# Will this change to a Trainium2 kernel pass its check?

The kernel runs 3 model parts in a row (electra, cnx2, lstm) on the 8 cores of one Trainium2 chip. It is written with Tile and Bass and kept as a source tree under src/, which a build step joins into one file. The check builds it, runs it in the instruction-level simulator with the race detector on, and compares the outputs with a reference. The source before the change passes.

## The change

~~~diff
--- a/src/common/views.py
+++ b/src/common/views.py
@@ -8,4 +8,7 @@
 def repeat(ap, count):
     dims = [list(d) for d in ap.ap]
     return bass.AP(ap.tensor, ap.offset, [dims[0], [0, count], *dims[1:]])
+def edges(ap, halo):
+    part, k, n = (list(d) for d in ap.ap)
+    return bass.AP(ap.tensor, ap.offset, [part, k, [n[0] * (n[1] - halo), 2], [n[0], halo]])
 
--- a/src/electra/layer.py
+++ b/src/electra/layer.py
@@ -1,4 +1,5 @@
 from src.cnx2 import prepare as cnx2
+from src.common.pe import spin
 from src.electra import attend, ffn, leave, loads, qkv, rows
 from src.lstm import prepare as lstm
 def run(env, s, small, behind_mix, by_pool):
@@ -18,4 +19,5 @@
     leave.turn(env, s, marks)
     cnx2.cols(env, s, 1, (2, 0))
     lstm.initial(env, s, (2, 1))
+    spin(env, s, (3, 1), 1)
 
--- a/src/electra/leave.py
+++ b/src/electra/leave.py
@@ -1,9 +1,11 @@
 from concourse import mybir
 from concourse.alu_op_type import AluOpType as Op
 from src.common.exchange import Mail
-from src.common.pe import spin, transpose
-from src.electra.config import A_ROWS, B_ROWS, HALO, KEEP, WIN
+from src.common.pe import transpose
+from src.common.views import edges, repeat, spread
+from src.electra.config import A_ROWS, B_ROWS, D, HALO, KEEP, WIN
 Act = mybir.ActivationFunctionType
+QUARTER = D // 4
 def turn(env, s, marks):
     nc, a, ident, col, pe, act, dve, xb = env.nc, env.arena, env.arena["ident"], env.arena["col_a"], s.pe, s.act, s.dve, env.arena["c_xb"]
     for k in range(4):
@@ -11,7 +13,6 @@
         ps = s.take(bank)[:, 0:WIN]
         dve.hold(nc.tensor, marks[k])
         m = pe(transpose(env, ps, a["e_nx"][0:WIN, 128 * k:128 * k + 128], ident[0:WIN, 0:WIN]))
-        spin(env, s, (3, 1), 0 if k < 3 else 3)
         if k % 2:
             pe.hold(nc.scalar, m)
             s.give(bank, act, act(nc.scalar.activation(xb[:, k, :], ps, Act.Identity, bias=col[:, 12 + k:13 + k], scale=col[:, 8 + k:9 + k])))
@@ -21,25 +22,22 @@
     act.hold(nc.vector, act.n)
     dve.hold(nc.vector, dve.n)
     s.need(nc.vector, "edge")
-    for i, edge in enumerate((slice(0, HALO), slice(WIN - HALO, WIN))):
-        dve(nc.vector.tensor_scalar(out=xb[:, 0:4, edge], in0=xb[:, 0:4, edge], scalar1=a["edge"][:, i:i + 1], scalar2=None, op0=Op.mult))
-    s.note("c_xb", (dve, dve.n))
+    rim, mask = edges(xb[:, 0:4, :], HALO), repeat(spread(a["edge"][:], HALO), 4)
+    s.note("c_xb", (dve, dve(nc.vector.tensor_tensor(out=rim, in0=rim, in1=mask, op=Op.mult))))
     s.done(pe, pe.n, "e_nx")
     s.done(act, act.n, "col_a")
     s.done(dve, dve.n, "col_a")
 class Share:
     def __init__(self, env):
-        self.env, self.mail, self.i = env, Mail(env, "e_y0"), 0
+        self.env, self.mails = env, []
     def quarter(self, s):
-        i, self.i = self.i, self.i + 1
-        a, cols = self.env.arena, slice(128 * i, 128 * i + 128)
+        a, i, mail = self.env.arena, len(self.mails), Mail(self.env, f"e_y0{len(self.mails)}")
+        self.mails.append(mail)
         s.need(self.env.nc.gpsimd, "e_y0")
-        self.mail.send(self.env, a["e_y0all"][:, :, cols], a["e_y0"][:, cols], "repeat", "R p f -> S p R f", shared=True)
-        if i == 3:
-            self.mail.close(s, ["e_y0all"], ["e_y0"])
-def store(env):
-    nc, a, y = env.nc, env.arena, env.outs[0]
-    al = a["e_y0all"]
+        mail.send(self.env, a[f"e_y0all{i}"][:], a["e_y0"][:, QUARTER * i:QUARTER * i + QUARTER], "repeat", "R p f -> S p R f", shared=True)
+        mail.close(s, [f"e_y0all{i}"], ["e_y0"])
+def store(env, i):
+    nc, al, y = env.nc, env.arena[f"e_y0all{i}"], env.outs[0][:, QUARTER * i:QUARTER * i + QUARTER]
     nc.sync.dma_start(out=y[256:640, :].rearrange("(r p) d -> p r d", p=B_ROWS), in_=al[HALO:HALO + B_ROWS, :, :])
     nc.sync.dma_start(out=y[0:256, :].rearrange("(r p) d -> p r d", p=A_ROWS), in_=al[WIN:KEEP, :, :])
 
--- a/src/electra/plan.py
+++ b/src/electra/plan.py
@@ -23,5 +23,5 @@
 ]
 ROWS = [("e_rows", (1, 6, D), BF16)]
 KEPT = [("e_y0", (KEEP, D), BF16)]
-SHARED = [("e_y0all", (KEEP, HEADS, D), BF16)]
+SHARED = [(f"e_y0all{i}", (KEEP, HEADS, D // 4), BF16) for i in range(4)]
 
--- a/src/lstm/layer.py
+++ b/src/lstm/layer.py
@@ -10,7 +10,7 @@
 from src.lstm.recur import Recurrence
 Act = mybir.ActivationFunctionType
 FILL = {
-    0: "spin 3", 1: "rows 0, columns, spin 4", 2: "rows 1, rows 2, bias, gain 0 6, spin 1", 3: "sums 0 6, gain 6 12, spin 3", 4: "0.project, spin 2, 0.flip",
+    0: "spin 3", 1: "rows 0, columns, spin 4", 2: "rows 1, bias, gain 0 6, spin 2", 3: "sums 0 6, gain 6 12, rows 2, spin 1", 4: "0.project, spin 2, 0.flip",
     5: "sums 6 12, spin 2", 6: "0.up 0 6, spin 2", 7: "0.up 6 12, spin 2", 8: "0.turn, 1.project, spin 1, 1.flip", 9: "0.down 0 1", 10: "0.down 2, 1.up 0 5",
     11: "1.up 5 12",
 }
@@ -18,7 +18,7 @@
 TAIL = """2.keep 11, 2.project, spin 1, 2.flip, 2.share_x 0, 2.share_x 1, 1.turn, 0.total, sqrt, 1.down 0 1 2, after x1_2, 1.share_parts, 0.share_out,
     2.up 0 6, 2.up 6 12, 2.finish, 2.share_parts, 1.total, after precv2, 1.share_out, spin 9, 2.total, 2.share_out"""
 RESIDUAL = {2: 0, 5: 1, 7: 2}
-STORES = {5: "e_y0all", 10: "l_y1r"}
+STORES = {**{4 + i: f"e_y0all{i}" for i in range(4)}, **{8 + t: f"l_y1r{t}" for t in range(3)}}
 class Stages:
     def __init__(self, env, s, posts, y0):
         self.env, self.s, self.posts, self.share = env, s, posts, y0
@@ -39,7 +39,7 @@
     def gain(self, a, b):
         prepare.mlp_gain(self.env, self.s, range(a, b))
     def sums(self, a, b):
-        prepare.mlp_sums(self.env, self.s, range(a, b), (2, 1))
+        prepare.mlp_sums(self.env, self.s, range(a, b), (3, 0))
     def sqrt(self):
         tables.warm(self.env, self.s, Act.Sqrt)
     def y0(self):
@@ -64,7 +64,7 @@
     for p, line in zip(posts, (posts[-1].p_mail.sent, posts[-1].o_mail.sent)):
         stores.append(line)
         s.done(line, line.n, f"l_out{p.g}")
-    s.settle(env.nc.scalar, *(p.o_mail.arrived for p in posts), y0.mail.arrived, *stores)
+    s.settle(env.nc.scalar, *(m.arrived for m in (*(p.o_mail for p in posts), *y0.mails)), *stores)
     return posts
 def step(env, s, rec, posts, i, stages):
     nc = env.nc
--- a/src/lstm/plan.py
+++ b/src/lstm/plan.py
@@ -21,6 +21,6 @@
     ("l_psend", (128, 2, H), BF16), ("l_precv", (128, 3, 8, UNITS), BF16),
     ("l_own", (128, 2, UNITS), BF16), ("l_diag", (128, 128), BF16),
 ]
-STORED = [("l_y1r", (128, 3, 768), BF16)]
+STORED = [(f"l_y1r{t}", (128, 768), BF16) for t in range(3)]
 SHARED = [(f"l_out{g}", (128, 8, UNITS), BF16) for g in range(3)]
 
--- a/src/lstm/post.py
+++ b/src/lstm/post.py
@@ -22,7 +22,7 @@
     def residual(self):
         a, g, r, row = self.a, self.g, self.r, BATCH * self.steps[0]
         rows = slice(row % 128, row % 128 + r)
-        src = a["l_y1r"][rows, row // 128, bass.ds(self.env.pid["pool"] % 4 * UNITS, UNITS)]
+        src = a[f"l_y1r{row // 128}"][rows, bass.ds(self.env.pid["pool"] % 4 * UNITS, UNITS)]
         self.s.need(self.nc.gpsimd, f"l_y1r{row // 128}")
         self.before("xo_made", self.nc.gpsimd, 2)
         if rows.start:
--- a/src/lstm/rows.py
+++ b/src/lstm/rows.py
@@ -22,11 +22,11 @@
         for k in range(3):
             mm = transpose(env, ps[:, 128 * k:128 * k + 128], a["y1t"][:, 3 * h + k, 128 * t:128 * t + 128], a["ident"][:])
         s.pe.hold(nc.scalar, s.pe(mm))
-        c = s.act(nc.scalar.activation(a["l_y1r"][:, t, 384 * h:384 * h + 384], ps[:, 0:384], Act.Copy))
+        c = s.act(nc.scalar.activation(a[f"l_y1r{t}"][:, 384 * h:384 * h + 384], ps[:, 0:384], Act.Copy))
         s.give((2, h), s.act, c)
     s.note(f"l_y1r{t}", (s.act, c))
     s.done(s.pe, s.pe.n, "y1t", "ident")
-    s.done(s.act, c, "l_y1r")
-def store(env):
-    env.nc.sync.dma_start(out=env.outs[1].rearrange("(t p) c -> p t c", p=128), in_=env.arena["l_y1r"][:])
+    s.done(s.act, c, f"l_y1r{t}")
+def store(env, t):
+    env.nc.sync.dma_start(out=env.outs[1][128 * t:128 * t + 128, :].rearrange("p (n c) -> p n c", c=256), in_=env.arena[f"l_y1r{t}"][:].rearrange("p (n c) -> p n c", c=256))
 
--- a/src/schedule.py
+++ b/src/schedule.py
@@ -34,12 +34,14 @@
                     lambda i: ((lloads.state(env), cloads.small(env, 1)), ())[i])
         pauses = [w0[1:] + thin("sp", 14, 22), w1[0:1] + w_in[1:3], w1[1:] + w_in[3:5] + thin("sp", 30, 32), w_in[5:6] + thin("sp", 22, 30), w_in[6:8] + up[0:3], []]
         cnx2.run(env, s, pauses, {p: lambda banks, g=g: lprepare.join(env, s, g, banks) for g, p in enumerate((2, 3, 4, 5))})
-        posts = lstm.run(env, s, [up[3:5], lloads.mlp_small(env) + up[5:6], up[6:8], wo[0:4], wo[4:8], md[0:1], [], md[1:3], md[3:5], md[5:6]])
+        posts = lstm.run(env, s, [up[3:5], lloads.mlp_small(env) + up[5:6], up[6:8], wo[0:4], wo[4:8], *([m] for m in md)])
         banks = [b[:] for b in env.arena.banks]
         for line in (s.pe, s.act, s.dve):
             s.done(line, line.n, *banks)
-    leave.store(env)
-    lrows.store(env)
+    for i in range(4):
+        leave.store(env, i)
+    for t in range(3):
+        lrows.store(env, t)
     for p in posts:
         p.store()
 
~~~

## Review

The diff moves the e_y0 share from one Mail to four, splits e_y0all and l_y1r into several tiles and changes STORES in src/lstm/layer.py. This look follows that hunk: how do run and step use STORES, stores, y0 and settle, and in which step does each share quarter go out?

~~~text
$ cat -n src/lstm/layer.py | sed -n '1,80p'
1	from concourse import mybir
2	from src.common import tables
3	from src.common.exchange import Mail
4	from src.common.pe import linger, spin
5	from src.electra import leave
6	from src.lstm import prepare, rows
7	from src.lstm.config import STEPS, TILES
8	from src.lstm.last import Last
9	from src.lstm.post import Post
10	from src.lstm.recur import Recurrence
11	Act = mybir.ActivationFunctionType
12	FILL = {
13	    0: "spin 3", 1: "rows 0, columns, spin 4", 2: "rows 1, rows 2, bias, gain 0 6, spin 1", 3: "sums 0 6, gain 6 12, spin 3", 4: "0.project, spin 2, 0.flip",
14	    5: "sums 6 12, spin 2", 6: "0.up 0 6, spin 2", 7: "0.up 6 12, spin 2", 8: "0.turn, 1.project, spin 1, 1.flip", 9: "0.down 0 1", 10: "0.down 2, 1.up 0 5",
15	    11: "1.up 5 12",
16	}
17	LEE = {1: "y0", 2: "y0", 3: "y0", 4: "y0", 5: "0.share_x 0", 6: "0.share_x 1", 9: "1.share_x 0", 10: "1.share_x 1", 11: "0.share_parts"}
18	TAIL = """2.keep 11, 2.project, spin 1, 2.flip, 2.share_x 0, 2.share_x 1, 1.turn, 0.total, sqrt, 1.down 0 1 2, after x1_2, 1.share_parts, 0.share_out,
19	    2.up 0 6, 2.up 6 12, 2.finish, 2.share_parts, 1.total, after precv2, 1.share_out, spin 9, 2.total, 2.share_out"""
20	RESIDUAL = {2: 0, 5: 1, 7: 2}
21	STORES = {5: "e_y0all", 10: "l_y1r"}
22	class Stages:
23	    def __init__(self, env, s, posts, y0):
24	        self.env, self.s, self.posts, self.share = env, s, posts, y0
25	    def __call__(self, names):
26	        for name, *args in (n.split() for n in names.split(",") if n.strip()):
27	            tile, _, what = name.rpartition(".")
28	            getattr(self.posts[int(tile)] if tile else self, what)(*(int(x) if x.isdigit() else x for x in args))
29	    def after(self, name):
30	        self.s.need(self.env.nc.gpsimd, name)
31	    def spin(self, n):
32	        spin(self.env, self.s, (1, 0), n)
33	    def rows(self, t):
34	        rows.turn(self.env, self.s, t)
35	    def columns(self):
36	        prepare.mlp_columns(self.env, self.s)
37	    def bias(self):
38	        prepare.mlp_bias(self.env, self.s)
39	    def gain(self, a, b):
40	        prepare.mlp_gain(self.env, self.s, range(a, b))
41	    def sums(self, a, b):
42	        prepare.mlp_sums(self.env, self.s, range(a, b), (2, 1))
43	    def sqrt(self):
44	        tables.warm(self.env, self.s, Act.Sqrt)
45	    def y0(self):
46	        self.share.quarter(self.s)
47	def run(env, s, loads):
48	    mails = {n: Mail(env, f"l_{n}") for n in ("x00", "x01", "x10", "x11", "p0", "p1", "p2", "o0", "o1", "o2")}
49	    posts = [(Last if g == 2 else Post)(env, s, g, steps, [mails[f"x{g % 2}{h}"] for h in range(2)], mails[f"p{g}"], mails[f"o{g}"]) for g, steps in enumerate(TILES)]
50	    rec, y0 = Recurrence(env, s), leave.Share(env)
51	    stages, stores = Stages(env, s, posts, y0), []
52	    env.stream.issue(s, loads[0], gate=s.board["y1_sent"][0])
53	    tables.warm(env, s, Act.Sigmoid)
54	    rows.gather(env, s, 0, 1)
55	    for i in range(STEPS):
56	        step(env, s, rec, posts, i, stages)
57	        env.stream.issue(s, loads[i + 1] if i + 1 < len(loads) else [], gate=(s.dve, rec.copied))
58	        if i in STORES:
59	            stores.append(rec.mails[i % 2].sent)
60	            s.done(stores[-1], stores[-1].n, STORES[i])
61	    rec.close()
62	    rec.mails[(STEPS - 1) % 2].arrived.hold(env.nc.vector, rec.arrived[STEPS])
63	    stages(TAIL)
64	    for p, line in zip(posts, (posts[-1].p_mail.sent, posts[-1].o_mail.sent)):
65	        stores.append(line)
66	        s.done(line, line.n, f"l_out{p.g}")
67	    s.settle(env.nc.scalar, *(p.o_mail.arrived for p in posts), y0.mail.arrived, *stores)
68	    return posts
69	def step(env, s, rec, posts, i, stages):
70	    nc = env.nc
71	    if i == 0:
72	        env.stream.hold(nc.tensor, "l_bin", "l_wback")
73	        s.need(nc.tensor, "l_start", "l_win")
74	        rec.bias(0)
75	        rec.gates_h(0, stop=False)
76	        spin(env, s, (1, 0), 6)
77	        linger(env, s, (1, 0), s.board["y1_sent"][0], 2)
78	        for h in range(2):
79	            s.need(nc.tensor, f"y1t{h}")
80	            mm = rec.gates_x(0, range(3 * h, 3 * h + 3), stop=h == 1)
~~~

Lines 58 to 60 and 67 of src/lstm/layer.py answer the first part: a store step takes rec.mails[i % 2].sent, marks a tile done with its count, and settle receives y0.mail.arrived. LEE line 17 sends the quarters in steps 1 to 4. The diff now closes every Mail in Share.quarter. Which lines define Mail, send, close, sent, arrived, settle and the release of tiles?

~~~text
$ grep -rnE 'class |def (close|send|settle|done|need|note|hold|take|give|release|recv|spin)|alloc_semaphore|Mail\(|\.sent|\.arrived' src
src/electra/leave.py:30:class Share:
src/electra/leave.py:32:        self.env, self.mail, self.i = env, Mail(env, "e_y0"), 0
src/electra/attend.py:13:    mail = Mail(env, "e_mix")
src/electra/attend.py:92:    s.note("e_mixR", (mail.arrived, b))
src/electra/attend.py:93:    s.note("e_mix_sent", (mail.sent, mail.sent.n))
src/cnx2/layer.py:7:    h_mail, y_mail = ([Mail(env, f"c_{n}{h}", renew=h == 1) for h in range(2)] for n in "hy")
src/cnx2/layer.py:8:    z_mail = Mail(env, "c_z", renew=True)
src/cnx2/layer.py:10:        env.stream.issue(s, loads[i], gate=(mail.sent, mail.sent.n))
src/cnx2/layer.py:30:        linger(env, s, (1, 0), (h_mail[0].sent, h_mail[0].sent.n), 1)
src/cnx2/layer.py:46:        linger(env, s, (3, 1), (y_mail[0].sent, y_mail[0].sent.n), 1)
src/cnx2/layer.py:51:        s.note(f"y1all{h}", (h_mail[h].arrived, m))
src/cnx2/layer.py:52:        s.note("y1_sent", (h_mail[h].sent, h_mail[h].sent.n))
src/cnx2/response.py:10:    s.note("c_sizes", (mail.arrived, mail.send(env, a["c_sizes"][:], a["c_ssq"][:, 0:MT], "repeat", "R p f -> S p R f")))
src/cnx2/conv.py:70:        s.note(f"c_hall{h}", (mails[h].arrived, m))
src/cnx2/ffn.py:48:        mail[0].sent.hold(e, mail[0].sent.n)
src/cnx2/ffn.py:49:        mail[1].sent.hold(e, mail[1].sent.n)
src/cnx2/ffn.py:69:            s.note(f"c_recv{h}", (mail[h].arrived, arrived))
src/common/arena.py:10:class Arena:
src/common/lines.py:3:class Line:
src/common/lines.py:5:        self.sem, self.step, self.n, self.name = tc.alloc_semaphore(name, fresh=fresh), step, 0, name
src/common/lines.py:11:    def hold(self, engine, mark):
src/common/lines.py:13:class Section:
src/common/lines.py:17:    def done(self, line, mark, *names):
src/common/lines.py:20:    def settle(self, engine, *keep):
src/common/lines.py:34:    def close_lines(self):
src/common/lines.py:38:    def note(self, name, *marks):
src/common/lines.py:40:    def need(self, engine, *names):
src/common/lines.py:48:    def give(self, bank, line, mark):
src/common/lines.py:50:    def take(self, bank):
src/common/stream.py:4:class Load:
src/common/stream.py:7:class Stream:
src/common/stream.py:10:        self.ring = [env.tc.alloc_semaphore(f"load{i}") for i in range(RING)]
src/common/stream.py:24:            sem = self.env.tc.alloc_semaphore(f"own{self.own}")
src/common/stream.py:39:    def hold(self, engine, *names, first=None):
src/common/waits.py:1:class Waits:
src/common/env.py:4:class Env:
src/common/exchange.py:3:class Mail:
src/common/exchange.py:6:        self.arrived = Line(env.tc, f"{name}_in", ARRIVED, fresh=True)
src/common/exchange.py:7:        env.transfers.append(self.arrived)
src/common/exchange.py:10:        self.sent = Line(env.tc, f"{self.name}_out{len(self.outs) or ''}", env.nc.gpsimd.remote_dma_broadcast_local_sem_inc)
(86 lines in all)
~~~

The grep placed Line and the Section methods in src/common/lines.py and Mail in src/common/exchange.py. This look opens src/common/lines.py: how do done, settle and close_lines treat the lines of the four new mails and the tile names given to them?

~~~text
$ cat -n src/common/lines.py | sed -n '1,60p'
1	from contextlib import contextmanager
2	from src.common.waits import Waits
3	class Line:
4	    def __init__(self, tc, name, step=1, fresh=False):
5	        self.sem, self.step, self.n, self.name = tc.alloc_semaphore(name, fresh=fresh), step, 0, name
6	        self.wait = Waits(self.sem)
7	    def __call__(self, inst):
8	        inst.then_inc(self.sem, self.step)
9	        self.n += self.step
10	        return self.n
11	    def hold(self, engine, mark):
12	        self.wait(engine, mark)
13	class Section:
14	    def __init__(self, env, done):
15	        self.env, self.done_at, self.board, self.credit, self.settled = env, done, {}, {}, set()
16	        self.pe, self.act, self.dve, self.pool = env.lines
17	    def done(self, line, mark, *names):
18	        whole = [self.env.arena[n][:] if isinstance(n, str) else self.env.arena.pair_of(n) for n in names]
19	        self.done_at.setdefault((line.sem, mark), []).extend(whole)
20	    def settle(self, engine, *keep):
21	        last, kept = {}, {line.sem.num for line in (*self.env.lines, *keep)}
22	        for line in self.env.transfers:
23	            if line.n and line.sem.num not in kept:
24	                last[line.sem.num] = (line.sem, line.n)
25	                self.settled.add(line.sem.num)
26	        for sem, mark in self.env.stream.ends():
27	            last[sem.num] = (sem, mark)
28	        for sem, mark in last.values():
29	            engine.wait_ge(sem, mark)
30	        dropped = [self.done_at.pop(key) for key in list(self.done_at) if key[0].num in last]
31	        listed = {t.tensor.name for tensors in self.done_at.values() for t in tensors}
32	        bare = {t.tensor.name: t for tensors in dropped for t in tensors if t.tensor.name not in listed}
33	        self.done_at.setdefault((self.pe.sem, self.pe.n), []).extend(bare.values())
34	    def close_lines(self):
35	        for line in (*self.env.lines, *self.env.transfers):
36	            if line.n and line.sem.num not in self.settled:
37	                self.done_at.setdefault((line.sem, line.n), [])
38	    def note(self, name, *marks):
39	        self.board[name] = marks
40	    def need(self, engine, *names):
41	        for name in names:
42	            for line, mark in self.board[name]:
43	                line.hold(engine, mark)
44	    def meet(self, *engines):
45	        for engine in engines:
46	            for line in self.env.lines:
47	                line.hold(engine, line.n)
48	    def give(self, bank, line, mark):
49	        self.credit[bank] = (line, mark)
50	    def take(self, bank):
51	        if bank in self.credit:
52	            line, mark = self.credit.pop(bank)
53	            line.hold(self.env.nc.tensor, mark)
54	        return self.env.arena.banks[bank[0]][:, bank[1], :]
55	@contextmanager
56	def section(env, name):
57	    done = {}
58	    with env.tc.tile_critical(name=name, done=done):
59	        sec = Section(env, done)
60	        yield sec
~~~

The same grep placed Mail in src/common/exchange.py at line 3, with arrived made at line 6 and sent at line 10, the latter possibly more than once. This look asks: when is sent made or renewed, what does send increment, and what does close do with the out and in tiles?

~~~text
$ cat -n src/common/exchange.py | sed -n '1,50p'
1	from src.common.lines import Line
2	ARRIVED = 16
3	class Mail:
4	    def __init__(self, env, name, renew=False):
5	        self.name, self.renew, self.outs = name, renew, []
6	        self.arrived = Line(env.tc, f"{name}_in", ARRIVED, fresh=True)
7	        env.transfers.append(self.arrived)
8	        self.own(env)
9	    def own(self, env):
10	        self.sent = Line(env.tc, f"{self.name}_out{len(self.outs) or ''}", env.nc.gpsimd.remote_dma_broadcast_local_sem_inc)
11	        self.outs.append(self.sent)
12	        env.transfers.append(self.sent)
13	    def send(self, env, dst, src, kind, pattern, shared=False, **sizes):
14	        if self.renew and self.sent.n:
15	            self.own(env)
16	        env.nc.gpsimd.remote_dma_broadcast_einops(dst, src, self.arrived.sem, self.sent.sem, sizes=sizes or None, **{kind: pattern})
17	        self.arrived.n += ARRIVED * (2 if shared else 1)
18	        self.sent.n += self.sent.step
19	        return self.arrived.n
20	    def close(self, s, dst, src):
21	        s.done(self.arrived, self.arrived.n, *dst)
22	        for sent in self.outs:
23	            s.done(sent, sent.n, *src)
24	def hello(env, s):
25	    a, mail = env.arena, Mail(env, "hello")
26	    s.need(env.nc.gpsimd, "half")
27	    mail.send(env, a["hello"][:].rearrange("p (r f) -> p r f", f=1), a["half"][0:1, 0:1], "repeat", "R p f -> S p R f")
28	    mail.close(s, ["hello"], ["half"])
~~~

Line 10 of src/common/exchange.py makes sent without fresh and line 6 makes arrived with fresh=True, only when a Mail is constructed; line 14 renews sent only with renew. Lines 20 to 33 of src/common/lines.py drop done keys of lines not kept and pass bare tiles to PE. Hazards to weigh: placement of the new tiles, sems of late mails, counts of rec.mails sent, bank (3, 0). Where are these tiles, banks and rec.mails named?

~~~text
$ grep -rnE 'e_y0|l_y1r|"c_xb"|"edge"|\(3, ?[01]\)|\(2, ?[01h]\)|self\.mails|mlp_sums|SHARED|STORED|rows\.turn' src
src/electra/layer.py:19:    cnx2.cols(env, s, 1, (2, 0))
src/electra/layer.py:20:    lstm.initial(env, s, (2, 1))
src/electra/rows.py:16:    for (rows, out), bank in zip(spread, ((2, 0), (2, 1), (3, 0), (3, 1))):
src/electra/rows.py:39:    spin(env, s, (3, 1), 2)
src/electra/rows.py:56:    linger(env, s, (3, 1), s.board["e_mix_sent"][0], 3)
src/electra/rows.py:62:    spin(env, s, (3, 1), 2)
src/electra/plan.py:25:KEPT = [("e_y0", (KEEP, D), BF16)]
src/electra/plan.py:26:SHARED = [("e_y0all", (KEEP, HEADS, D), BF16)]
src/electra/leave.py:8:    nc, a, ident, col, pe, act, dve, xb = env.nc, env.arena, env.arena["ident"], env.arena["col_a"], s.pe, s.act, s.dve, env.arena["c_xb"]
src/electra/leave.py:14:        spin(env, s, (3, 1), 0 if k < 3 else 3)
src/electra/leave.py:23:    s.need(nc.vector, "edge")
src/electra/leave.py:25:        dve(nc.vector.tensor_scalar(out=xb[:, 0:4, edge], in0=xb[:, 0:4, edge], scalar1=a["edge"][:, i:i + 1], scalar2=None, op0=Op.mult))
src/electra/leave.py:26:    s.note("c_xb", (dve, dve.n))
src/electra/leave.py:32:        self.env, self.mail, self.i = env, Mail(env, "e_y0"), 0
src/electra/leave.py:36:        s.need(self.env.nc.gpsimd, "e_y0")
src/electra/leave.py:37:        self.mail.send(self.env, a["e_y0all"][:, :, cols], a["e_y0"][:, cols], "repeat", "R p f -> S p R f", shared=True)
src/electra/leave.py:39:            self.mail.close(s, ["e_y0all"], ["e_y0"])
src/electra/leave.py:42:    al = a["e_y0all"]
src/electra/ffn.py:10:BANKS = ((3, 0), (3, 1), (1, 0), (1, 1))
src/electra/ffn.py:20:        spin(env, s, (3, 1), 0 if k < 3 else 3)
src/electra/ffn.py:63:    spin(env, s, (3, 1), 2)
src/electra/ffn.py:66:    m = pool(nc.gpsimd.tensor_tensor(out=a["e_y0"][:], in0=a["e_nx"][:], in1=vec[:, 1, :], op=Op.mult))
src/electra/ffn.py:68:    s.note("e_y0", (pool, pool(nc.gpsimd.tensor_tensor(out=a["e_y0"][:], in0=a["e_y0"][:], in1=vec[:, 2, :], op=Op.add))))
src/electra/ffn.py:72:    s.done(pool, pool.n, "e_vec", "e_bias", "e_x1", "e_nx", "e_y0")
src/electra/qkv.py:58:    s.give((3, 0), dve, m)
src/cnx2/layer.py:34:        spin(env, s, (3, 0), 2)
src/cnx2/layer.py:36:        spin(env, s, (3, 0), 2)
src/cnx2/layer.py:45:        spin(env, s, (3, 1), 3 if b == 0 else 1)
src/cnx2/layer.py:46:        linger(env, s, (3, 1), (y_mail[0].sent, y_mail[0].sent.n), 1)
src/cnx2/response.py:21:    bank, den, sc, hid = s.take((3, 1)), a["c_den"], a["c_scale"], a["c_hid"]
src/cnx2/response.py:27:    spin(env, s, (3, 0), 1)
src/cnx2/response.py:30:    s.give((3, 1), dve, m)
src/cnx2/plan.py:7:SHARED = [("c_xb", (128, KT, WIN), BF16)]
src/cnx2/conv.py:11:    s.need(nc.tensor, "c_xb", f"c_diag{b}")
src/cnx2/conv.py:17:                                      rhs=a["c_xb"][:, source(HK * h + i), j:j + OWN], start=j == 0, stop=j == TAPS - 1)
src/cnx2/conv.py:19:    s.done(s.pe, s.pe.n, f"c_diag{b}", "c_xb")
src/cnx2/conv.py:31:    total = s.take((2, 1))[:, PAD:PAD + OWN]
src/cnx2/conv.py:40:    s.give((2, 1), dve, m)
src/cnx2/conv.py:42:    squares = s.take((2, 0))[:, PAD:PAD + OWN]
src/cnx2/conv.py:55:    s.give((2, 0), act, m)
(82 lines in all)
~~~

Lines 59 and 62 of src/lstm/layer.py take counts from rec.mails and rec.arrived, built by Recurrence, which line 10 imports from src/lstm/recur.py. Those lines did not show how each sent count rises. This look asks: does Recurrence renew sent, when does it send per step, and what orders two sends on one mail?

~~~text
$ cat -n src/lstm/recur.py | sed -n '1,80p'
1	from concourse import mybir
2	from concourse.alu_op_type import AluOpType as Op
3	from src.common.arena import BF16
4	from src.common.exchange import Mail
5	from src.lstm.config import BATCH, CT, SLOTS, STEPS, V, XK, weight_slot
6	Act = mybir.ActivationFunctionType
7	G = 4 * V
8	class Recurrence:
9	    def __init__(self, env, s):
10	        self.env, self.s, self.mails = env, s, [Mail(env, f"l_h{i}", renew=True) for i in range(2)]
11	        self.arrived = {}
12	    def bank(self, i):
13	        return self.env.arena.banks[0][:, i % 2, 0:G]
14	    def gates(self, i, lhs, w, slots, start=False, stop=False):
15	        ps = self.bank(i)
16	        for c in slots:
17	            for j in range(CT):
18	                mm = self.env.nc.tensor.matmul(ps[BATCH * j:BATCH * j + BATCH, :].rearrange("p (g v) -> p g v", g=4), lhsT=lhs(c),
19	                                               rhs=w(c)[:, :, V * j:V * j + V], start=start and c == 0, stop=stop and c == slots[-1])
20	        return mm
21	    def bias(self, i):
22	        a = self.env.arena
23	        self.s.take((0, i % 2))
24	        return self.gates(i, lambda c: a["ones"][0:1, 0:BATCH], lambda c: a["l_bin"][:], [0], start=True)
25	    def gates_x(self, i, slots=range(XK), stop=False):
26	        a = self.env.arena
27	        return self.gates(i, lambda c: a["y1t"][:, c, BATCH * i:BATCH * i + BATCH], lambda c: a["l_win"][:, c, :, :], slots, stop=stop)
28	    def gates_h(self, i, stop=True):
29	        a, nc = self.env.arena, self.env.nc
30	        if i in self.arrived:
31	            self.mails[(i - 1) % 2].arrived.hold(nc.tensor, self.arrived[i])
32	        mm = self.gates(i, lambda c: a["l_hT"][:, i, BATCH * c:BATCH * c + BATCH], lambda c: a["l_wback"][:, weight_slot(c), :, :], range(SLOTS), stop=stop)
33	        self.ready = self.s.pe(mm) if stop else None
34	    def cell(self, i):
35	        s, nc, a = self.s, self.env.nc, self.env.arena
36	        ps, gc, m2 = self.bank(i), a["l_gc"], a["l_m"]
37	        iff = a["l_if"][:, i % 2, :]
38	        s.pe.hold(nc.scalar, self.ready)
39	        s.act(nc.scalar.activation(gc[:, 0:V], ps[:, 2 * V:3 * V], Act.Tanh))
40	        m = s.act(nc.scalar.activation(iff, ps[:, 0:2 * V], Act.Sigmoid))
41	        s.act.hold(nc.vector, m)
42	        self.terms = s.dve(nc.vector.tensor_tensor(out=a["l_t"][:], in0=iff, in1=gc[:], op=Op.mult))
43	        self.out_gate = s.act(nc.scalar.activation(a["l_o"][:], ps[:, 3 * V:4 * V], Act.Sigmoid))
44	        s.give((0, i % 2), s.act, self.out_gate)
45	        mail = self.mails[i % 2]
46	        mail.sent.hold(nc.vector, mail.sent.n)
47	        if i + 1 < STEPS:
48	            s.dve.hold(nc.vector, s.dve(nc.vector.tensor_tensor(out=m2[:], in0=iff, in1=gc[:], op=Op.mult)))
49	            s.dve(nc.vector.tensor_tensor(out=gc[:, V:2 * V], in0=m2[:, 0:V], in1=m2[:, V:2 * V], op=Op.add))
50	    def share(self, i):
51	        env, s, nc, a = self.env, self.s, self.env.nc, self.env.arena
52	        oT, cT = s.take((1, 1)).bitcast(BF16)[0:V, 0:128], s.take((1, 0))[0:V, 0:128]
53	        hs, mail, ident = a["l_hs"][:, i % 2, :], self.mails[i % 2], a["ident"]
54	        s.dve.hold(nc.tensor, self.terms)
55	        nc.tensor.matmul(cT, lhsT=a["l_t"][:, 0:V], rhs=ident[:], start=True, stop=False)
56	        m = s.pe(nc.tensor.matmul(cT, lhsT=a["l_t"][:, V:2 * V], rhs=ident[:], start=False, stop=True))
57	        s.act.hold(nc.tensor, self.out_gate)
58	        self.turned = s.pe(nc.tensor.transpose(oT, a["l_o"][:], ident[:]))
59	        s.pe.hold(nc.scalar, m)
60	        t = s.act(nc.scalar.activation(a["l_tc"][:], cT, Act.Tanh))
61	        s.give((1, 0), s.act, t)
62	        s.pe.hold(nc.vector, self.turned)
63	        s.act.hold(nc.vector, t)
64	        m = s.dve(nc.vector.tensor_tensor(out=hs, in0=oT, in1=a["l_tc"][:], op=Op.mult))
65	        s.give((1, 1), s.dve, m)
66	        s.dve.hold(nc.gpsimd, m)
67	        self.copied = m
68	        dst = a["l_hT"][:, i + 1, :].rearrange("p (k f) -> p k f", k=3)
69	        self.arrived[i + 1] = mail.send(env, dst, hs, "repeat", "R (k q) f -> S (q R) k f", k=3, q=16)
70	    def close(self):
71	        s = self.s
72	        s.done(s.pe, s.pe.n, "l_hT", "l_wback", "l_win", "y1t", "l_bin", "ones", "l_t", "l_o")
73	        s.done(s.act, s.act.n, "l_if", "l_o", "l_gc", "l_tc")
74	        s.done(s.dve, s.dve.n, "l_if", "l_o", "l_gc", "l_m", "l_tc", "l_t", "l_hs")
75	        for mail in self.mails:
76	            mail.close(s, ["l_hT"], ["l_hs"])
~~~

The diff's src/schedule.py hunk splits the stores into seven calls after posts is returned; its surrounding lines did not show where PLAN lists are entered. This look asks: in what order do the sections open, and where are the shared and stored tiles allocated?

~~~text
$ cat -n src/schedule.py | sed -n '1,60p'
1	from src.cnx2 import layer as cnx2
2	from src.cnx2 import loads as cloads
3	from src.common import columns, constants, exchange
4	from src.common.lines import section
5	from src.common.map import place
6	from src.electra import layer as electra
7	from src.electra import leave
8	from src.electra import loads as eloads
9	from src.lstm import layer as lstm
10	from src.lstm import loads as lloads
11	from src.lstm import prepare as lprepare
12	from src.lstm import rows as lrows
13	def start(env, s):
14	    nc, groups = env.nc, env.stream.issue_groups
15	    x, small = eloads.first(env)
16	    env.stream.issue(s, x)
17	    env.read_core_index("sp")
18	    groups(s, nc.scalar, small[0:2], small[2:3], small[3:])
19	    constants.build(env, s, 3072)
20	    exchange.hello(env, s)
21	    env.read_core_index("pool")
22	    groups(s, nc.gpsimd, eloads.residual(env), eloads.rows(env), columns.loads(env, "e_stage", eloads.vectors(env)))
23	def run(env):
24	    place(env.arena)
25	    constants.identity(env)
26	    with section(env, "main") as s:
27	        start(env, s)
28	        thin = lambda queue, a, b: lloads.w_back(env, queue)[a:b]
29	        w0, w1 = (cloads.weights(env, b) for b in range(2))
30	        w_in, mlp = lloads.w_in(env), lloads.mlp(env)
31	        wo, up, md = mlp[0:8], mlp[8:16], mlp[16:22]
32	        electra.run(env, s, cloads.small(env, 0) + w_in[0:1],
33	                    lambda: w0[0:1] + thin("sp", 0, 14) + lloads.initial(env),
34	                    lambda i: ((lloads.state(env), cloads.small(env, 1)), ())[i])
35	        pauses = [w0[1:] + thin("sp", 14, 22), w1[0:1] + w_in[1:3], w1[1:] + w_in[3:5] + thin("sp", 30, 32), w_in[5:6] + thin("sp", 22, 30), w_in[6:8] + up[0:3], []]
36	        cnx2.run(env, s, pauses, {p: lambda banks, g=g: lprepare.join(env, s, g, banks) for g, p in enumerate((2, 3, 4, 5))})
37	        posts = lstm.run(env, s, [up[3:5], lloads.mlp_small(env) + up[5:6], up[6:8], wo[0:4], wo[4:8], md[0:1], [], md[1:3], md[3:5], md[5:6]])
38	        banks = [b[:] for b in env.arena.banks]
39	        for line in (s.pe, s.act, s.dve):
40	            s.done(line, line.n, *banks)
41	    leave.store(env)
42	    lrows.store(env)
43	    for p in posts:
44	        p.store()
~~~

Line 10 of src/lstm/recur.py renews both mails, so each step from 2 on has its own sent line, and lines 58 to 60 and 67 of src/lstm/layer.py pass those of the steps in STORES to settle as lines to keep. Line 24 of src/schedule.py calls place from src/common/map.py; the grep showed only part of its list. This look asks: where does place put the tiles of SHARED and STORED, in what order, and who lies beside them?

~~~text
$ cat -n src/common/map.py | sed -n '1,80p'
1	from src.cnx2 import plan as cnx2
2	from src.common import constants
3	from src.common.arena import TOTAL, nbytes
4	from src.electra import plan as electra
5	from src.lstm import plan as lstm
6	def place(a):
7	    small = a.stack(0, constants.PLAN + cnx2.CONSTS + cnx2.SHARED + lstm.CONSTS)
8	    weights = a.stack(small, electra.WEIGHTS)
9	    assert a.stack(small, lstm.MLP + lstm.POST_ROWS) <= weights
10	    kept = a.stack(weights, electra.KEPT + cnx2.MAIL + cnx2.KEPT)
11	    state = a.stack(kept, lstm.STATE)
12	    a.stack(kept + sum(nbytes(*t[1:]) for t in lstm.STATE[0:3]) + 1024, electra.ROWS)
13	    bridge = a.stack(state, electra.CONSTS + electra.BRIDGE)
14	    work = max(a.stack(bridge, electra.FRONT), a.stack(bridge, electra.BACK), a.stack(state, cnx2.WORK))
15	    cweights = a.stack(work, cnx2.WEIGHTS)
16	    assert a.stack(work, lstm.POST) <= cweights
17	    assert a.stack(cweights, lstm.RECUR + lstm.STORED) <= TOTAL
18	    for t in electra.SHARED + lstm.SHARED:
19	        a.share(*t)
~~~

Lines 17 to 33 of src/common/lines.py hand (sem, mark) keys to tile_critical through done, and four kept arrived lines, seven kept sent lines and lazily built mails change how many semaphores and keys exist. No line showed a limit on semaphores or keys. This look asks: in the library, where are alloc_semaphore and tile_critical defined?

~~~text
$ grep -rnE 'def (alloc_semaphore|tile_critical|_?release_sem\w*|free_sem\w*)|fresh|done_at|[Tt]oo many|out of semaphores|MAX_\w*SEM\w*|no free sem' lib/concourse
(library or docs, not printed)
~~~

Lines 7 to 19 of src/common/map.py stack STORED last and share SHARED tiles one by one; 3 x 768 x 2 bytes for l_y1r is unchanged in sum. The library grep placed alloc_semaphore at lib/concourse/tile_rust.pyi:734 and tile_critical at 849. The bank hazard stays open, since the first list was cut before src/lstm: who takes and gives banks there, and who frees bank (3, 0)?

~~~text
$ grep -rnE 'take\(|give\(|bank|\([0-3], [0-9ah]|l_y1r|FREE|spin\(|linger\(' src/lstm
src/lstm/recur.py:12:    def bank(self, i):
src/lstm/recur.py:13:        return self.env.arena.banks[0][:, i % 2, 0:G]
src/lstm/recur.py:15:        ps = self.bank(i)
src/lstm/recur.py:23:        self.s.take((0, i % 2))
src/lstm/recur.py:36:        ps, gc, m2 = self.bank(i), a["l_gc"], a["l_m"]
src/lstm/recur.py:44:        s.give((0, i % 2), s.act, self.out_gate)
src/lstm/recur.py:52:        oT, cT = s.take((1, 1)).bitcast(BF16)[0:V, 0:128], s.take((1, 0))[0:V, 0:128]
src/lstm/recur.py:61:        s.give((1, 0), s.act, t)
src/lstm/recur.py:65:        s.give((1, 1), s.dve, m)
src/lstm/config.py:6:TILES = (range(0, 4), range(4, 8), range(8, 12))
src/lstm/layer.py:21:STORES = {5: "e_y0all", 10: "l_y1r"}
src/lstm/layer.py:31:    def spin(self, n):
src/lstm/layer.py:32:        spin(self.env, self.s, (1, 0), n)
src/lstm/layer.py:42:        prepare.mlp_sums(self.env, self.s, range(a, b), (2, 1))
src/lstm/layer.py:76:        spin(env, s, (1, 0), 6)
src/lstm/layer.py:77:        linger(env, s, (1, 0), s.board["y1_sent"][0], 2)
src/lstm/layer.py:100:        linger(env, s, (1, 0), (rec.mails[i % 2].sent, rec.mails[i % 2].sent.n), 1)
src/lstm/last.py:8:    banks = {"project": (0, 0), "flip": (0, 1), "up": (0, 0), "turn": ((1, 1), (0, 1), (1, 0)), "down": ((3, 0), (2, 0), (2, 1)), "total": (0, 0)}
src/lstm/last.py:11:        a, nc, s, bank, x = self.a, self.nc, self.s, self.banks["up"], self.X()
src/lstm/last.py:14:            linger(self.env, s, (1, 0), (self.x_mails[0].sent, self.x_mails[0].sent.n), 2)
src/lstm/last.py:16:        ps = (s.take(bank) if first == 0 else a.banks[bank[0]][:, bank[1], :])[0:self.r, 0:384]
src/lstm/last.py:30:        ps, mv = a.banks[self.banks["up"][0]][0:r, self.banks["up"][1], :], a["l_mv"][0:r, i, :]
src/lstm/last.py:41:        s.give(self.banks["up"], s.dve, z[2])
src/lstm/last.py:45:        banks = [s.take(bank)[0:r, :] for bank in self.banks["down"]]
src/lstm/last.py:49:                mm = nc.tensor.matmul(banks[n], lhsT=a["l_hid"][:, i, m, 0:r], rhs=a["l_wmdown"][:, m, 512 * n:512 * n + 512], start=m == 0, stop=m == 2)
src/lstm/last.py:51:                    self.leave(n, banks[n], s.pe(mm))
src/lstm/last.py:56:        a, nc, s, r, bank = self.a, self.nc, self.s, self.r, self.banks["turn"][m]
src/lstm/last.py:57:        ps, out, b = s.take(bank)[:, 0:r], a["l_hid"][:, self.ring, m, 0:r], a["l_bmup"][:, m:m + 1]
src/lstm/last.py:66:        s.give(bank, *h)
src/lstm/last.py:77:        s.give(self.banks["down"][n], line, m)
src/lstm/rows.py:21:        ps = s.take((2, h))
src/lstm/rows.py:25:        c = s.act(nc.scalar.activation(a["l_y1r"][:, t, 384 * h:384 * h + 384], ps[:, 0:384], Act.Copy))
src/lstm/rows.py:26:        s.give((2, h), s.act, c)
src/lstm/rows.py:27:    s.note(f"l_y1r{t}", (s.act, c))
src/lstm/rows.py:29:    s.done(s.act, c, "l_y1r")
src/lstm/rows.py:31:    env.nc.sync.dma_start(out=env.outs[1].rearrange("(t p) c -> p t c", p=128), in_=env.arena["l_y1r"][:])
src/lstm/plan.py:6:    ("l_bin", (1, 4, UNITS), BF16), ("l_bo", (1, UNITS), BF16), ("l_bmd", (1, UNITS), BF16), ("l_stage", (27, 128), BF16),
src/lstm/plan.py:24:STORED = [("l_y1r", (128, 3, 768), BF16)]
src/lstm/prepare.py:15:def initial(env, s, bank):
src/lstm/prepare.py:17:    h0, ps = a["l_h0p"][:].rearrange("b (s c) -> b s c", s=SLOTS), s.take(bank).bitcast(BF16)
(70 lines in all)
~~~

The library grep pointed to lib/concourse/tile_rust.pyi line 849 for tile_critical, whose done map receives the keys built in src/common/lines.py lines 17 to 37. What rule for keys does the stub give there?

~~~text
$ cat -n lib/concourse/tile_rust.pyi | sed -n '849,928p'
(library or docs, not printed)
~~~

The list gave layer.py line 42 and last.py line 8 for bank pairs, but was cut after line 17 of src/lstm/prepare.py and showed no line of src/lstm/post.py; the library stub gave only a signature of tile_critical, so its rule for keys stays open. The schedule hunk also puts md[5] behind step 9, while FILL has 0.down there. Which bank holds sums and project, and which loads does down hold?

~~~text
$ grep -rnE 'banks = |wmdown|stream\.hold|def (project|flip|down|total|mlp_sums|mlp)\(|take\((self|bank)\b|give\((bank|self)|l_sum|in ks|start=k' src/lstm
src/lstm/layer.py:72:        env.stream.hold(nc.tensor, "l_bin", "l_wback")
src/lstm/last.py:8:    banks = {"project": (0, 0), "flip": (0, 1), "up": (0, 0), "turn": ((1, 1), (0, 1), (1, 0)), "down": ((3, 0), (2, 0), (2, 1)), "total": (0, 0)}
src/lstm/last.py:16:        ps = (s.take(bank) if first == 0 else a.banks[bank[0]][:, bank[1], :])[0:self.r, 0:384]
src/lstm/last.py:18:            mm = nc.tensor.matmul(ps, lhsT=x[:, k, :], rhs=a["l_wmup"][:, k, :], start=k == 0, stop=k == SLOTS - 1)
src/lstm/last.py:38:        s.need(nc.vector, "l_sums", "l_bmup")
src/lstm/last.py:40:        z = [s.dve(nc.vector.scalar_tensor_tensor(out=a["l_z"][0:r, i, c], in0=a["l_sums"][0:r, c], scalar=mv[:, 0:1], in1=ps[:, c], op0=Op.mult, op1=Op.add)) for c in cols]
src/lstm/last.py:41:        s.give(self.banks["up"], s.dve, z[2])
src/lstm/last.py:44:        self.env.stream.hold(nc.tensor, "l_wmdown")
src/lstm/last.py:45:        banks = [s.take(bank)[0:r, :] for bank in self.banks["down"]]
src/lstm/last.py:49:                mm = nc.tensor.matmul(banks[n], lhsT=a["l_hid"][:, i, m, 0:r], rhs=a["l_wmdown"][:, m, 512 * n:512 * n + 512], start=m == 0, stop=m == 2)
src/lstm/last.py:52:        s.done(s.pe, s.pe.n, "l_hid", "l_wmdown", "l_z", "l_diag")
src/lstm/last.py:54:        s.done(s.dve, s.dve.n, "l_z", "l_mv", "l_sums", "l_psend", "l_diag", "l_hid")
src/lstm/last.py:57:        ps, out, b = s.take(bank)[:, 0:r], a["l_hid"][:, self.ring, m, 0:r], a["l_bmup"][:, m:m + 1]
src/lstm/last.py:66:        s.give(bank, *h)
src/lstm/last.py:77:        s.give(self.banks["down"][n], line, m)
src/lstm/plan.py:4:MLP = [("l_wmup", (128, SLOTS, MID), BF16), ("l_wmdown", (128, 3, H), BF16), ("l_wo", (128, SLOTS, UNITS), BF16)]
src/lstm/plan.py:15:    ("l_staged", (27, 128), BF16), ("l_tr", (128, SLOTS, ROWS), BF16), ("l_X", (128, 2, SLOTS, ROWS), BF16), ("l_z", (128, 2, MID), BF16), ("l_sums", (128, MID), F32), ("l_zf", (128, MID), F32),
src/lstm/prepare.py:10:    env.stream.hold(nc.gpsimd, "l_h0")
src/lstm/prepare.py:17:    h0, ps = a["l_h0p"][:].rearrange("b (s c) -> b s c", s=SLOTS), s.take(bank).bitcast(BF16)
src/lstm/prepare.py:24:    s.give(bank, s.dve, m2)
src/lstm/prepare.py:25:    env.stream.hold(nc.vector, "l_c0")
src/lstm/prepare.py:32:    env.stream.hold(nc.tensor, "l_win", first=2 * g + 2)
src/lstm/prepare.py:34:        ps = s.take(bank)[:, PAD:PAD + 2 * UNITS].rearrange("p (k u) -> p k u", k=2)
src/lstm/prepare.py:40:            s.give(bank, s.act, s.act(nc.scalar.activation(out, ps, Act.Copy)))
src/lstm/prepare.py:43:            s.give(bank, s.dve, s.dve(nc.vector.tensor_copy(out=out, in_=ps)))
src/lstm/prepare.py:49:    env.stream.hold(nc.vector, "l_stage")
src/lstm/prepare.py:59:    env.stream.hold(nc.tensor, "l_wmup")
src/lstm/prepare.py:68:    for k in ks:
src/lstm/prepare.py:77:def mlp_sums(env, s, ks, bank):
src/lstm/prepare.py:79:    ps = (s.take(bank) if ks[0] == 0 else a.banks[bank[0]][:, bank[1], :])[:, 0:MID]
src/lstm/prepare.py:81:    for k in ks:
src/lstm/prepare.py:82:        mm = nc.tensor.matmul(ps, lhsT=a["ones"][:], rhs=a["l_wmup"][:, k, :], start=k == 0, stop=k == SLOTS - 1)
src/lstm/prepare.py:85:        m = s.dve(nc.vector.tensor_scalar(out=a["l_sums"][:], in0=ps, scalar1=-1.0, scalar2=None, op0=Op.mult))
src/lstm/prepare.py:86:        s.give(bank, s.dve, m)
src/lstm/prepare.py:87:        s.note("l_sums", (s.dve, m))
src/lstm/prepare.py:89:        s.done(s.dve, m, "l_sums")
src/lstm/post.py:36:        self.env.stream.hold(self.nc.tensor, name)
src/lstm/post.py:45:    def project(self):
src/lstm/post.py:48:        ps = s.take(bank)[0:r, 0:UNITS]
src/lstm/post.py:49:        self.env.stream.hold(nc.tensor, "l_wo")
(64 lines in all)
~~~

The grep showed that mlp_sums takes its bank at ks[0] == 0 (prepare.py line 79) and gives it back at line 86, and that last.py line 44 holds l_wmdown. It did not show the banks of Post.project and Post.flip, the loads Post.down holds, or the key rule of tile_critical; these stay open. Does the changed kernel pass with these weighed as unlikely faults?

## Verdict

1. The change splits e_y0all in four and l_y1r in three, gives each y0 quarter its own Mail, spreads the stores, moves rows 2 and the sums bank, and merges two edge multiplies.
2. Before, one arrived count covered four sends. Now each Mail has its own arrived and sent (exchange.py 6-12), and close records both. settle keeps every y0 arrived line and waits for the y0 sent lines, since Share.quarter puts them in transfers before settle runs (lines.py 20-33). No count is shared. Closed.
3. STORES takes rec.mails[i % 2].sent of steps 4 to 10. Renewal (exchange.py 14-15, recur.py 10) gives each of these steps its own line, kept through stores. Quarters leave in steps 1 to 4 (layer.py 17), and each e_y0all tile also has its arrived key, each l_y1r tile its ACT key. Closed, except the library's key rule and semaphore supply, which were not read.
4. STORED is stacked last (map.py 17) with the same total, 3 x 768 x 2 bytes per partition. The address rule of share was not read; open.
5. Sums hold their bank from step 3 to step 5 (prepare.py 79-86). rows 2 takes (2, 0) and (2, 1) (rows.py 21) inside that span, so (3, 0) avoids a clash. Whether 0.project or 0.flip in step 4 uses (3, 0) is open and weighs most; likely not.
6. md[4] goes out after step 8 and md[5] after step 9; what Post.down holds is open. The likely outcome is a pass.

Forecast: passes.

## The check

~~~text
tile_stack_electra_cnx2_lstm.py: 43 modules, 1855 lines
Relative error of output 0 in the simulator: 4.166e-03
Relative error of output 1 in the simulator: 5.172e-03
Relative error of output 2 in the simulator: 6.201e-03
1 passed
~~~

## What the pass rests on

The check passed with relative errors 4.166e-03, 5.172e-03 and 6.201e-03, so the bank of the sums did not clash with the step 4 work in a way that the check reported. The bank choice in mlp_sums remains coupled with the move of rows 2. How does rows.turn write and view the (2, h) banks, and on which columns?

~~~text
$ cat -n src/lstm/rows.py | sed -n '1,33p'
1	from concourse import mybir
2	from src.cnx2.config import HK, OWN
3	from src.common.pe import transpose
4	Act = mybir.ActivationFunctionType
5	def gather(env, s, lo, hi):
6	    nc, a = env.nc, env.arena
7	    s.need(nc.vector, "y1all0")
8	    s.need(nc.scalar, "y1all1")
9	    for h in range(2):
10	        dst = a["y1t"][:].rearrange("p k (r t) -> p r k t", t=OWN)[:, lo:hi, HK * h:HK * h + HK, :]
11	        src = a["y1all"][:, h, lo:hi, :].rearrange("p r (k t) -> p r k t", k=HK)
12	        if h == 0:
13	            s.note("y1t0", (s.dve, s.dve(nc.vector.tensor_copy(out=dst, in_=src))))
14	        else:
15	            s.note("y1t1", (s.act, s.act(nc.scalar.activation(dst, src, Act.Copy))))
16	    s.done(s.dve, s.dve.n, "y1all", "y1t")
17	    s.done(s.act, s.act.n, "y1all", "y1t")
18	def turn(env, s, t):
19	    nc, a = env.nc, env.arena
20	    for h in range(2):
21	        ps = s.take((2, h))
22	        for k in range(3):
23	            mm = transpose(env, ps[:, 128 * k:128 * k + 128], a["y1t"][:, 3 * h + k, 128 * t:128 * t + 128], a["ident"][:])
24	        s.pe.hold(nc.scalar, s.pe(mm))
25	        c = s.act(nc.scalar.activation(a[f"l_y1r{t}"][:, 384 * h:384 * h + 384], ps[:, 0:384], Act.Copy))
26	        s.give((2, h), s.act, c)
27	    s.note(f"l_y1r{t}", (s.act, c))
28	    s.done(s.pe, s.pe.n, "y1t", "ident")
29	    s.done(s.act, c, f"l_y1r{t}")
30	def store(env, t):
31	    env.nc.sync.dma_start(out=env.outs[1][128 * t:128 * t + 128, :].rearrange("p (n c) -> p n c", c=256), in_=env.arena[f"l_y1r{t}"][:].rearrange("p (n c) -> p n c", c=256))
~~~

The earlier grep gave some of lines 77 to 89 of src/lstm/prepare.py for mlp_sums: the bank is taken at ks[0] == 0 and the later half reaches the bank without a take. The other lines of the function were not shown. Does anything between the two halves hold, save or reopen the accumulation in that bank?

~~~text
$ cat -n src/lstm/prepare.py | sed -n '56,90p'
56	    columns.turn(env, s, "l_staged", 27, (3, 1), "l_col", "l_colb")
57	def mlp_bias(env, s):
58	    nc, a, col, colb = env.nc, env.arena, env.arena["l_col"], env.arena["l_colb"]
59	    env.stream.hold(nc.tensor, "l_wmup")
60	    s.need(nc.tensor, "l_colb")
61	    m = fold.bias(env, s, a["l_wmup"], SLOTS, 3, colb[:, 12:24], col[:, 24:27], a["l_bmup"][:], (3, 1))
62	    s.note("l_bmup", (s.dve, m), (s.pe, s.pe.n))
63	    s.done(s.pe, s.pe.n, "l_colb")
64	def mlp_gain(env, s, ks):
65	    nc, a = env.nc, env.arena
66	    for e in (nc.scalar, nc.vector):
67	        s.need(e, "l_bmup", "l_colb")
68	    for k in ks:
69	        w, col = a["l_wmup"][:, k, :], a["l_col"][:, k:k + 1]
70	        if k % 2:
71	            m = s.act(nc.scalar.activation(w, w, Act.Copy, scale=col))
72	        else:
73	            m2 = s.dve(nc.vector.tensor_scalar_mul(w, w, col))
74	    s.note("l_wmup", (s.act, m), (s.dve, m2))
75	    s.done(s.act, m, "l_wmup", "l_col")
76	    s.done(s.dve, m2, "l_wmup", "l_col")
77	def mlp_sums(env, s, ks, bank):
78	    nc, a = env.nc, env.arena
79	    ps = (s.take(bank) if ks[0] == 0 else a.banks[bank[0]][:, bank[1], :])[:, 0:MID]
80	    s.need(nc.tensor, "l_wmup")
81	    for k in ks:
82	        mm = nc.tensor.matmul(ps, lhsT=a["ones"][:], rhs=a["l_wmup"][:, k, :], start=k == 0, stop=k == SLOTS - 1)
83	    if ks[-1] == SLOTS - 1:
84	        s.pe.hold(nc.vector, s.pe(mm))
85	        m = s.dve(nc.vector.tensor_scalar(out=a["l_sums"][:], in0=ps, scalar1=-1.0, scalar2=None, op0=Op.mult))
86	        s.give(bank, s.dve, m)
87	        s.note("l_sums", (s.dve, m))
88	        s.done(s.pe, s.pe.n, "ones", "l_wmup")
89	        s.done(s.dve, m, "l_sums")
~~~

Layer.py line 13 names 0.project and 0.flip in step 4 between the two halves of the sums, and post.py line 48 takes a bank whose value was not shown. This look asks: which banks do the stages of Post take?

~~~text
$ grep -rnE 'bank|def |take\(|give\(|stream\.hold|hold\(' src/lstm/post.py
10:    banks, root = RINGS, "pool"
11:    def __init__(self, env, s, g, steps, x_mails, p_mail, o_mail):
15:    def note(self, key, *marks):
17:    def need(self, engine, *keys):
19:    def before(self, key, engine, n=1):
22:    def residual(self):
29:            self.s.pool.hold(self.nc.gpsimd, self.s.pool.n)
32:            self.s.pool.hold(self.nc.gpsimd, self.s.pool.n)
34:    def bias(self, ps, name, cols=slice(0, UNITS)):
36:        self.env.stream.hold(self.nc.tensor, name)
38:    def keep(self, step):
45:    def project(self):
47:        bank, xo = self.banks["project"], a["l_xo"][0:r, g, :]
48:        ps = s.take(bank)[0:r, 0:UNITS]
49:        self.env.stream.hold(nc.tensor, "l_wo")
56:        s.pe.hold(nc.vector, m)
61:        s.give(bank, s.dve, x[1])
64:        s.dve.hold(nc.vector, x[1])
69:    def flip(self):
71:        ps, xs = s.take(self.banks["flip"]), a["l_xs"][0:r, self.ring, :]
77:        s.pe.hold(nc.scalar, m)
81:        s.give(self.banks["flip"], s.act, c)
85:    def X(self):
87:    def share_x(self, h):
98:    def scale(self):
106:    def up(self, first, end):
107:        a, nc, s, r, i, bank, ks = self.a, self.nc, self.s, self.r, self.ring, self.banks["up"], range(first, end)
110:        ps = (s.take(bank) if ks[0] == 0 else a.banks[bank[0]][:, bank[1], :])[0:r, 0:MID]
119:        s.pe.hold(nc.vector, m)
125:        s.give(self.banks["up"], s.dve, m2)
126:        s.dve.hold(nc.vector, m2)
131:    def turn(self):
133:        ps = s.take(self.banks["turn"])[:, 0:3 * r].rearrange("p (m r) -> p m r", m=3)
139:        s.pe.hold(nc.scalar, mark)
145:        s.give(self.banks["turn"], s.act, h)
148:    def down(self, *ns):
150:        self.env.stream.hold(nc.tensor, "l_wmdown")
154:            bank = self.banks["down"][n]
155:            ps = s.take(bank)[0:r, :]
162:                s.pe.hold(nc.scalar, m)
(49 lines in all)
~~~

The grep did not print the values of RINGS, so the banks of Post stay unshown; it did show project and flip taking their banks. prepare.py lines 79 to 82 show no restart between the halves, and rows.py line 21 takes (2, h). Does the move of the sums to (3, 0) carry the move of rows 2 into step 3?

The sums stay open in one PSUM bank from k = 0 to 5 in step 3 to k = 6 to 11 in step 5. In step 3 rows 2 now follows sums 0 6 and writes columns 0 to 383 of banks (2, 0) and (2, 1). Bank (3, 0) keeps the partial sums out of its way. With the sums back on (2, 1), take finds no credit and waits for nothing, and the transposes should replace the partial sums. l_sums and then output 2 should be wrong, with no deadlock.

~~~diff
--- a/src/lstm/layer.py
+++ b/src/lstm/layer.py
@@ -39,7 +39,7 @@
     def gain(self, a, b):
         prepare.mlp_gain(self.env, self.s, range(a, b))
     def sums(self, a, b):
-        prepare.mlp_sums(self.env, self.s, range(a, b), (3, 0))
+        prepare.mlp_sums(self.env, self.s, range(a, b), (2, 1))
     def sqrt(self):
         tables.warm(self.env, self.s, Act.Sqrt)
     def y0(self):
~~~

Wrong values: the build and the run likely finish, outputs 0 and 1 keep their errors near 4e-03 and 5e-03, and output 2 fails the comparison with a clearly larger error.

~~~text
tile_stack_electra_cnx2_lstm.py: 43 modules, 1855 lines
E   concourse.bass_interp.WorkerFailure: Worker process crashed during simulation: 1 (exit code 1), 2 (exit code 1), 3 (exit code 1), 4 (exit code 1), 5 (exit code 1), 6 (exit code 1), 7 (exit code 1), 8 (exit code 1)
E   Worker 1 raised RuntimeError: I-2401: start=True matmul into pair2 clears the has_written bits of its PSUM bank on partitions 0-127 while an accumulation group is still open there (no stop=True yet): that group's next start=False matmul would overwrite its partial sums instead of accumulating
E   caused by RuntimeError: in instruction I-2401: OpDebugInfo(OpDebugInfoData { op_name: None, tensorizer_id: None, filename: Some("tile_stack_electra_cnx2_lstm.py"), lineno: Some(358), bass_funcname: Some("common_pe__transpose"), kernel_name: Some("test_tile_stack_electra_cnx2_lstm:timed_kernel"), 
E   (The other workers' errors are in this exception's `raised`, and on stderr.)
1 failed
~~~

## Why

In src/lstm/layer.py, sums 0 6 opens an accumulation group in step 3 and sums 6 12 ends it in step 5. The change puts rows 2 after sums 0 6, and rows.turn transposes into banks (2, 0) and (2, 1). With the sums on (3, 0) the check passed. With only their bank set back to (2, 1), worker 1 reported a start=True matmul from common_pe__transpose into pair2 while a group was open in that bank. The runs do not isolate the split mails, the stores, the edge multiply or the later loads.

The try's forecast slipped in expecting a finished run with a wrong output 2: the simulation stopped with a RuntimeError.

In these runs, the kernel held when no rows transpose entered the sums' bank between their two halves, and failed when one did.

Read before the verdict: src/lstm/layer.py:1-80, src/common/lines.py:1-60, src/common/exchange.py:1-50, src/lstm/recur.py:1-80, src/schedule.py:1-60, src/common/map.py:1-80, lib/concourse/tile_rust.pyi:849-928.
